# Will this change to a Trainium2 kernel pass its check?

The kernel runs 3 model parts in a row (electra, cnx2, lstm) on the 8 cores of one Trainium2 chip. It is written with Tile and Bass and kept as a source tree under src/, which a build step joins into one file. The check builds it, runs it in the instruction-level simulator with the race detector on, and compares the outputs with a reference. The source before the change passes.

## The change

~~~diff
--- a/src/cnx2/loads.py
+++ b/src/cnx2/loads.py
@@ -11,8 +11,8 @@
     env.stream.load(w.rows.loads())
     w.up, w.down = env.tile(f"c_wup{b}", [128, KT, HALF], BF16), env.tile(f"c_wdn{b}", [128, MT, D], BF16)
     up, down = I("w_up").rearrange("(k p) n -> p k n", p=128), I("w_down").rearrange("(k p) n -> p k n", p=128)
-    env.stream.load([(w.up, w.up[:, k, :], up[:, k, :]) for k in range(KT)])
-    env.stream.load([(w.down, w.down[:, k:k + 2, :], down[:, k:k + 2, :]) for k in range(0, MT, 2)])
+    env.stream.load([(w.up, w.up[:, k, s], up[:, k, s]) for k in range(KT) for s in (slice(0, HALF // 2), slice(HALF // 2, HALF))])
+    env.stream.load([(w.down, w.down[:, k, :], down[:, k, :]) for k in range(MT)])
     return w
 def columns(env, b, w):
     w.rows.columns(env.tile(f"c_cols{b}", [128, w.rows.n], F32), plan.VECS)
--- a/src/cnx2/window.py
+++ b/src/cnx2/window.py
@@ -21,13 +21,15 @@
         for side, flag in ((LEFT, HAS_LEFT), (RIGHT, HAS_RIGHT)):
             nc.gpsimd.tensor_scalar(out=t[:, :, side], in0=t[:, :, side], scalar1=env.c.scalar(flag), scalar2=None, op0=ALU.mult)
     return t
-def add_own(env, x, po, s):
+def add_own(env, x, po):
     for k in range(KT):
-        env.nc.vector.tensor_tensor(out=x[:, k, s], in0=x[:, k, s], in1=po[:, k, s], op=ALU.add)
-def next_window(env, x, pr):
-    win = env.tile("c_win1", [128, KT, WINDOW], BF16)
+        env.nc.vector.tensor_tensor(out=x[:, k, MID], in0=x[:, k, MID], in1=po[:, k, MID], op=ALU.add)
+def next_window(env, x, po, pr):
+    add, win = env.nc.vector.tensor_tensor, env.tile("c_win1", [128, KT, WINDOW], BF16)
+    for side in (LEFT, RIGHT):
+        add(out=x[:, :, side], in0=x[:, :, side], in1=po[:, :, side], op=ALU.add)
     for k in range(KT):
-        env.nc.vector.tensor_tensor(out=win[:, k, :], in0=x[:, k, :], in1=pr[:, k, :], op=ALU.add)
+        add(out=win[:, k, :], in0=x[:, k, :], in1=pr[:, k, :], op=ALU.add)
     return win
 def output(env, x, pr):
     out = env.tile("c_x2", [128, KT, PAIR], BF16)
--- a/src/electra/attend.py
+++ b/src/electra/attend.py
@@ -3,12 +3,11 @@
 from src.common.norms import transposes
 from src.electra import plan
 from src.electra.config import E, KT, SCALE, TOKENS, TT
-ORDER = (0, 1, 2, 3, 4)
 FIRST = 384
 def tile_of_x(env, w, xT, a):
-    tp = env.bank(plan.TURN[ORDER.index(a) % 2], [128, KT, 128], BF16, f"e_xtp{a}")
+    tp = env.bank(plan.TURN[a % 2], [128, KT, 128], BF16, f"e_xtp{a}")
     transposes(env.nc, tp, w.x[a][:], 128, KT, env.c.eye)
-    copy = env.nc.scalar.copy if a in (2, 3) else env.nc.vector.tensor_copy
+    copy = env.nc.scalar.copy if a % 2 else env.nc.vector.tensor_copy
     copy(out=xT[:, :, 128 * a:128 * a + 128], in_=tp[:])
 def queries(env, w):
     nc, pick = env.nc, env.c.eye[0:2, 0:1].broadcast_to([2, 128])
@@ -18,13 +17,14 @@
     def project(a):
         y, at = banks[a // 3], 128 * (a % 3)
         chain(nc, y[:, at:at + 128], [(w.first[:], pick)] + [(w.wqk[:, k, :], xT[:, k, 128 * a:128 * a + 128]) for k in range(KT)])
-    for i, a in enumerate(ORDER):
+    for a in range(TT):
         tile_of_x(env, w, xT, a)
-        if i:
-            project(ORDER[i - 1])
+        if a >= 2:
+            project(a - 2)
     nc.vector.tensor_scalar(out=qT[:, 0:FIRST], in0=banks[0][0:E, :], scalar1=SCALE, scalar2=None, op0=ALU.mult)
     nc.vector.tensor_copy(out=kT[:, 0:FIRST], in_=banks[0][E:2 * E, :])
-    project(ORDER[-1])
+    project(TT - 2)
+    project(TT - 1)
     nc.scalar.mul(out=qT[:, FIRST:], in_=banks[1][0:E, :], mul=SCALE)
     nc.scalar.copy(out=kT[:, FIRST:], in_=banks[1][E:2 * E, :])
     return xT, qT, kT
--- a/src/electra/loads.py
+++ b/src/electra/loads.py
@@ -14,12 +14,11 @@
     proj = lambda n: I(n).rearrange("(k p) e -> p k e", p=128)
     row = lambda n: I(n).rearrange("(o n) -> o n", o=1)
     x = [(t, t[:], I("x")[128 * a:128 * a + 128, :]) for a, t in enumerate(w.x)]
-    for a in (0, 2, 4):
+    load([(w.wqk, w.wqk[:, :, E * j:E * j + E], proj(f"w_{n}")) for j, n in enumerate("qk")], queue=nc.scalar)
+    for a in (0, 1, 2, 4):
         load([x[a]])
-    for a in (1, 3):
-        load([x[a]], queue=nc.scalar)
-    load([(w.wqk, w.wqk[:, :, E * j:E * j + E], proj(f"w_{n}")) for j, n in enumerate("qk")], queue=nc.scalar)
-    load([(w.wv, w.wv[:], proj("w_v"))])
+    load([x[3]], queue=nc.scalar)
+    load([(w.wv, w.wv[:], proj("w_v"))], queue=nc.scalar)
     nc.gpsimd.memset(w.first[:], 0.0)
     load([(w.first, w.first[0:1, 0:E], row("b_q")), (w.first, w.first[0:1, E:2 * E], row("b_k")), (w.first, w.first[1:2, 0:E], row("b_v"))], queue=nc.gpsimd)
     return w
@@ -30,12 +29,12 @@
     w.rows = Rows(env, "e_rows", [(n, I(n)) for n in (*NORMS, "b_o", "b_up", "b_down")])
     load, up, down = env.stream.load, I("w_up").rearrange("(k p) n -> p k n", p=128), I("w_down").rearrange("(k p) n -> p k n", p=128)
     load([(w.wo, w.wo[16 * r:16 * r + 16, :, :], I("w_o")[64 * r:64 * r + 64, :].rearrange("(k p) n -> p k n", p=16)) for r in range(8)])
-    load([(w.wup, w.wup[:, k, :], up[:, k, :]) for k in range(KT)])
     load(w.rows.loads())
+    load([(w.wup, w.wup[:, k, s], up[:, k, s]) for k in range(KT) for s in (slice(0, HID // 2), slice(HID // 2, HID))])
     pid = env.c.rank()
     load([(w.xr, w.xr[0:LOW, :], I("x")[bass.ds(pid * LOW, LOW), :]), (w.xr, w.xr[LOW:OWN, :], I("x")[bass.ds(pid * HIGH + SPLIT, HIGH), :])])
     env.c.per_core(env.stream)
-    load([(w.wdn, w.wdn[:, k:k + 4, :], down[:, k:k + 4, :]) for k in range(0, HT, 4)])
+    load([(w.wdn, w.wdn[:, k:k + 2, :], down[:, k:k + 2, :]) for k in range(0, HT, 2)])
 def vectors(env, w):
     nc = env.nc
     w.rows.columns(env.tile("e_cols", [128, w.rows.n], F32), plan.VECS)
--- a/src/electra/mix.py
+++ b/src/electra/mix.py
@@ -36,11 +36,12 @@
     nc, m, out = env.nc, Mix(env, qT, kT), env.tile("e_mix", [E, HEADS, OWN], BF16)
     m.scores(0)
     m.exponentials(0)
+    m.scores(1)
     val = values(env, w, xT)
     mp = [env.bank(b, [128, n], F32, f"e_mp{b}") for b, n in zip(plan.MIX, (SPLIT, TOKENS - SPLIT))]
     for a in range(TT):
-        m.scores(a + 1)
         m.exponentials(a + 1)
+        m.scores(a + 2)
         m.turn(a)
         if a:
             m.values(mp[0] if a <= 2 else Shifted(mp[1]), val, a - 1)
--- a/src/schedule.py
+++ b/src/schedule.py
@@ -1,6 +1,5 @@
 from concourse import mybir
 from src.cnx2 import conv, down, grn, hand as c_hand, loads as c_loads, up, window
-from src.cnx2.config import MID, WINDOW
 from src.common import exchange
 from src.common.arena import Arena
 from src.common.consts import Consts, SLOTS
@@ -13,7 +12,7 @@
 from src.shared import Shared
 EXP, SQRT, SIGMOID = (getattr(mybir.ActivationFunctionType, n) for n in ("Exp", "Sqrt", "Sigmoid"))
 def electra(env, w, wc, sh):
-    env.fill.warm(6, e_plan.WARM)
+    env.fill.warm(9, e_plan.WARM)
     mixed = mix.mix(env, w, *attend.queries(env, w))
     mix.to_tokens(env, mixed, sh.mixK)
     env.preload(SQRT)
@@ -21,7 +20,7 @@
     c_loads.columns(env, 0, wc)
     c_loads.diagonals(env, 0, wc)
     env.fill("dve", 20)
-    env.fill.warm(5, e_plan.WARM)
+    env.fill.warm(9, e_plan.WARM)
     x1T, x1 = proj.attention_output(env, w, sh.mixK)
     yT, v, rn = e_hand.finish(env, w, ffn.up(env, w, x1T), x1)
     window.fill(env, yT, sh.win)
@@ -32,9 +31,8 @@
     x = window.residual(env, b, w, x, halo=b == 0)
     hid, ss = up.up(env, b, w, h)
     grn.share(env, ss, sh.ss[b])
-    env.fill("grn wait")
-    env.fill("dve", 22)
-    env.fill.warm(10, c_plan.WARM)
+    env.fill("dve", 12)
+    env.fill.warm(8, c_plan.WARM)
     grn.scale(env, hid, grn.factor(env, b, w, sh.ss[b]))
     down.down(env, b, w, hid, sh.po[b])
     return x
@@ -43,14 +41,14 @@
     c_loads.diagonals(env, 1, w[1])
     x = block(env, 0, w[0], sh.win, sh.win, sh)
     down.merge(env, sh.po[0], sh.pr[0], halo=True)
-    window.add_own(env, x, sh.po[0], slice(0, WINDOW))
-    env.fill("dve")
-    env.fill.warm(10, c_plan.WARM)
-    win = window.next_window(env, x, sh.pr[0])
+    window.add_own(env, x, sh.po[0])
+    env.fill("dve", 12)
+    env.fill.warm(8, c_plan.WARM)
+    win = window.next_window(env, x, sh.po[0], sh.pr[0])
     window.keep(env, x, sh.pr[0])
     x = block(env, 1, w[1], win, x, sh)
     down.merge(env, sh.po[1], sh.pr[1], halo=False)
-    window.add_own(env, x, sh.po[1], MID)
+    window.add_own(env, x, sh.po[1])
     s0, cell = start.start(env, wl)
     l_loads.split(env, wl)
     env.preload(SIGMOID)
@@ -75,7 +73,7 @@
             e_hand.store(env, sh.lo, sh.hi)
             wl = l_loads.gates(env)
             l_loads.post(env, wl)
-            env.fill.add("grn wait", lambda: l_loads.selector(env, wl))
+            l_loads.selector(env, wl)
             x2, s0, cell = cnx2(env, wc, wl, sh)
             c_hand.collect(env, c_hand.rows(env, x2), sh.y1c)
             c_hand.store(env, sh.y1c)
~~~

## Review

The diff changes the counts and arguments of many calls in src/schedule.py, drops the fill named "grn wait" and calls l_loads.selector directly. This look, which follows from those hunks, asks what order of calls and which arguments surround them in src/schedule.py.

~~~text
$ cat -n src/schedule.py | sed -n '1,80p'
1	from concourse import mybir
2	from src.cnx2 import conv, down, grn, hand as c_hand, loads as c_loads, up, window
3	from src.cnx2.config import MID, WINDOW
4	from src.common import exchange
5	from src.common.arena import Arena
6	from src.common.consts import Consts, SLOTS
7	from src.common.env import Env
8	from src.common.fill import Fill
9	from src.common.stream import Stream
10	from src.electra import attend, ffn, hand as e_hand, loads as e_loads, mix, plan as e_plan, proj
11	from src.cnx2 import plan as c_plan
12	from src.lstm import loads as l_loads, plan as l_plan, recur, start
13	from src.shared import Shared
14	EXP, SQRT, SIGMOID = (getattr(mybir.ActivationFunctionType, n) for n in ("Exp", "Sqrt", "Sigmoid"))
15	def electra(env, w, wc, sh):
16	    env.fill.warm(6, e_plan.WARM)
17	    mixed = mix.mix(env, w, *attend.queries(env, w))
18	    mix.to_tokens(env, mixed, sh.mixK)
19	    env.preload(SQRT)
20	    e_loads.vectors(env, w)
21	    c_loads.columns(env, 0, wc)
22	    c_loads.diagonals(env, 0, wc)
23	    env.fill("dve", 20)
24	    env.fill.warm(5, e_plan.WARM)
25	    x1T, x1 = proj.attention_output(env, w, sh.mixK)
26	    yT, v, rn = e_hand.finish(env, w, ffn.up(env, w, x1T), x1)
27	    window.fill(env, yT, sh.win)
28	    e_hand.collect(env, e_hand.rows(env, w, v, rn), sh.lo, sh.hi)
29	    env.fill.warm(8, e_plan.WARM)
30	def block(env, b, w, win, x, sh):
31	    h = conv.norm(env, b, w, conv.conv(env, b, w, win))
32	    x = window.residual(env, b, w, x, halo=b == 0)
33	    hid, ss = up.up(env, b, w, h)
34	    grn.share(env, ss, sh.ss[b])
35	    env.fill("grn wait")
36	    env.fill("dve", 22)
37	    env.fill.warm(10, c_plan.WARM)
38	    grn.scale(env, hid, grn.factor(env, b, w, sh.ss[b]))
39	    down.down(env, b, w, hid, sh.po[b])
40	    return x
41	def cnx2(env, w, wl, sh):
42	    c_loads.columns(env, 1, w[1])
43	    c_loads.diagonals(env, 1, w[1])
44	    x = block(env, 0, w[0], sh.win, sh.win, sh)
45	    down.merge(env, sh.po[0], sh.pr[0], halo=True)
46	    window.add_own(env, x, sh.po[0], slice(0, WINDOW))
47	    env.fill("dve")
48	    env.fill.warm(10, c_plan.WARM)
49	    win = window.next_window(env, x, sh.pr[0])
50	    window.keep(env, x, sh.pr[0])
51	    x = block(env, 1, w[1], win, x, sh)
52	    down.merge(env, sh.po[1], sh.pr[1], halo=False)
53	    window.add_own(env, x, sh.po[1], MID)
54	    s0, cell = start.start(env, wl)
55	    l_loads.split(env, wl)
56	    env.preload(SIGMOID)
57	    x2 = window.output(env, x, sh.pr[1])
58	    c_hand.publish(env, x2, sh.xT)
59	    return x2, s0, cell
60	def run(tc, ins, outs):
61	    nc = tc.nc
62	    with tc.sbuf_pool(name="arena", bufs=1) as sbuf, tc.psum_pool(name="banks", bufs=1) as psum, tc.manual_schedule():
63	        arena = Arena(sbuf, psum, [*SLOTS, *e_plan.SLOTS, *c_plan.SLOTS, *l_plan.SLOTS])
64	        env = Env(tc, nc, ins, outs, arena, Stream(tc))
65	        env.fill = Fill(env)
66	        env.c = Consts(nc, arena)
67	        env.preload(EXP)
68	        we = e_loads.first(env)
69	        sh = Shared(env)
70	        with exchange.opened(tc, sh.all(), 12) as env.ex:
71	            e_loads.second(env, we)
72	            wc = [c_loads.load(env, b) for b in range(2)]
73	            electra(env, we, wc[0], sh)
74	            env.c.selectors()
75	            e_hand.store(env, sh.lo, sh.hi)
76	            wl = l_loads.gates(env)
77	            l_loads.post(env, wl)
78	            env.fill.add("grn wait", lambda: l_loads.selector(env, wl))
79	            x2, s0, cell = cnx2(env, wc, wl, sh)
80	            c_hand.collect(env, c_hand.rows(env, x2), sh.y1c)
~~~

src/schedule.py:46-50 show add_own before a dve fill and the warm call, with next_window and keep after; line 35 runs the "grn wait" fill and line 37 warms with c_plan.WARM. This look, from env.fill at line 65, asks what a fill queues and runs, and what fill("dve", n) does when fewer items remain.

~~~text
$ cat -n src/common/fill.py | sed -n '1,50p'
1	from collections import deque
2	from src.common.consts import F32
3	class Fill:
4	    def __init__(self, env):
5	        self.env, self.queues, self.n = env, {}, 0
6	    def add(self, queue, piece):
7	        self.queues.setdefault(queue, deque()).append(piece)
8	    def __call__(self, queue, n=1000):
9	        q = self.queues.get(queue, ())
10	        for _ in range(min(n, len(q))):
11	            q.popleft()()
12	    def warm(self, n, bank):
13	        c, nc = self.env.c, self.env.nc
14	        t = self.env.bank(bank, [128, 512], F32, "warm")
15	        for _ in range(n):
16	            nc.tensor.matmul(out=t[:], lhsT=c.eye[:], rhs=c.ones[:], start=True, stop=True)
~~~

Fill is defined in a module imported at src/schedule.py:8. This grep, from the fill calls in the diff, asks which lines of src add work to a fill, call one, warm, or concern the selector.

~~~text
$ grep -rnE 'fill\b|selector|WARM|\.keep\(|add_own|next_window' src
src/electra/hand.py:8:    env.fill("dve")
src/electra/hand.py:9:    env.fill.warm(6, plan.WARM)
src/electra/plan.py:28:VECS, SPREAD, WARM = 1, (4, 5, 6, 7), 0
src/cnx2/window.py:4:def fill(env, yT, win):
src/cnx2/window.py:24:def add_own(env, x, po, s):
src/cnx2/window.py:27:def next_window(env, x, pr):
src/cnx2/plan.py:18:CONV, NORM, UP, GRN, DOWN, VECS, ROWS, WARM = (0, 1), (2, 3), (4, 5, 6), 7, (0, 1), 3, 2, 3
src/cnx2/loads.py:27:            env.fill.add("dve", lambda k=k, j=j: one(k, j))
src/schedule.py:8:from src.common.fill import Fill
src/schedule.py:16:    env.fill.warm(6, e_plan.WARM)
src/schedule.py:23:    env.fill("dve", 20)
src/schedule.py:24:    env.fill.warm(5, e_plan.WARM)
src/schedule.py:27:    window.fill(env, yT, sh.win)
src/schedule.py:29:    env.fill.warm(8, e_plan.WARM)
src/schedule.py:35:    env.fill("grn wait")
src/schedule.py:36:    env.fill("dve", 22)
src/schedule.py:37:    env.fill.warm(10, c_plan.WARM)
src/schedule.py:46:    window.add_own(env, x, sh.po[0], slice(0, WINDOW))
src/schedule.py:47:    env.fill("dve")
src/schedule.py:48:    env.fill.warm(10, c_plan.WARM)
src/schedule.py:49:    win = window.next_window(env, x, sh.pr[0])
src/schedule.py:50:    window.keep(env, x, sh.pr[0])
src/schedule.py:53:    window.add_own(env, x, sh.po[1], MID)
src/schedule.py:65:        env.fill = Fill(env)
src/schedule.py:74:            env.c.selectors()
src/schedule.py:78:            env.fill.add("grn wait", lambda: l_loads.selector(env, wl))
src/common/consts.py:32:                                fill=0.0, base=0, channel_multiplier=1)
src/common/consts.py:46:    def selectors(self):
src/common/env.py:13:    fill: Any = None
src/lstm/loads.py:41:def selector(env, w):
~~~

The fill lines show that a dve item is added at src/cnx2/loads.py:27 and that a call without n drains up to 1000, where the diff now asks 12 and 12. This look asks how many items each diagonals call adds and what each writes.

~~~text
$ cat -n src/cnx2/loads.py | sed -n '1,30p'
1	from src.common.consts import ALU, BF16, F32
2	from src.common.vecs import Rows
3	from src.cnx2 import plan
4	from src.cnx2.config import D, HALF, KT, MT, TAPS
5	class Block:
6	    pass
7	def load(env, b):
8	    w, I = Block(), lambda n: env.ins[f"cnx2_{n}{b}"]
9	    vectors = [("taps", I("taps").rearrange("j d -> (j d)"))] + [(n, I(n)) for n in ("grn", "g_a", "b_a", "b_down", "ls", "b_up")]
10	    w.rows = Rows(env, f"c_rows{b}", vectors)
11	    env.stream.load(w.rows.loads())
12	    w.up, w.down = env.tile(f"c_wup{b}", [128, KT, HALF], BF16), env.tile(f"c_wdn{b}", [128, MT, D], BF16)
13	    up, down = I("w_up").rearrange("(k p) n -> p k n", p=128), I("w_down").rearrange("(k p) n -> p k n", p=128)
14	    env.stream.load([(w.up, w.up[:, k, :], up[:, k, :]) for k in range(KT)])
15	    env.stream.load([(w.down, w.down[:, k:k + 2, :], down[:, k:k + 2, :]) for k in range(0, MT, 2)])
16	    return w
17	def columns(env, b, w):
18	    w.rows.columns(env.tile(f"c_cols{b}", [128, w.rows.n], F32), plan.VECS)
19	    w.bl = env.tile(f"c_bl{b}", [128, KT], F32)
20	    env.nc.gpsimd.tensor_tensor(out=w.bl[:], in0=w.rows.col("b_down", KT), in1=w.rows.col("ls", KT), op=ALU.mult)
21	def diagonals(env, b, w):
22	    w.diag = env.tile(f"c_diag{b}", [128, KT, TAPS, 128], BF16)
23	    def one(k, j):
24	        env.nc.vector.tensor_scalar(out=w.diag[:, k, j, :], in0=env.c.eye[:], scalar1=w.rows.col("taps", i=j * KT + k), scalar2=None, op0=ALU.mult)
25	    for k in range(KT):
26	        for j in range(TAPS):
27	            env.fill.add("dve", lambda k=k, j=j: one(k, j))
~~~

The grep shows one drain of dve items at src/electra/hand.py:8 besides those of src/schedule.py. This look, from w.diag, set by diagonals in src/cnx2/loads.py, asks in src/cnx2/conv.py what the convolution reads and over which taps it loops.

~~~text
$ cat -n src/cnx2/conv.py | sed -n '1,50p'
1	from src.common.consts import BF16, F32
2	from src.common.mm import chain
3	from src.common.norms import RowNorm, turn_affine
4	from src.cnx2 import plan
5	from src.cnx2.config import D, EPS, KT, PAIR, SKIP, SOURCE, TAPS
6	HALVES = 2
7	def conv(env, b, w, win):
8	    out = []
9	    for half in range(HALVES):
10	        u = env.bank(plan.CONV[half], [128, 384], F32, f"c{b}_u{half}")
11	        for i in range(3):
12	            k = 3 * half + i
13	            chain(env.nc, u[0:PAIR, 128 * i:128 * i + 128], [(win[:, SOURCE[b][k], SKIP + j:SKIP + j + PAIR], w.diag[:, k, j, :]) for j in range(TAPS)])
14	        out.append(u[0:PAIR, :])
15	    return out
16	def norm(env, b, w, u):
17	    nc = env.nc
18	    z, h = env.tile(f"c_z{b}", [PAIR, D], BF16), env.tile(f"c_h{b}", [128, KT, PAIR], BF16)
19	    rn = RowNorm(nc, env.c, env.tile(f"c_n{b}", [128, 32], F32), PAIR, EPS)
20	    rn.stats(u)
21	    rn.shift()
22	    rn.by_dve(z[:, 0:384], u[0])
23	    rn.by_act(z[:, 384:768], u[1])
24	    turn_affine(env, plan.NORM, h, z[:], PAIR, KT, w.rows.col("g_a", KT), w.rows.col("b_a", KT), f"c{b}_n")
25	    return h
~~~

src/cnx2/loads.py:25-27 show KT times TAPS dve items per block, each writing one matrix of w.diag, and src/cnx2/conv.py:13 reads w.diag for each k and each of TAPS taps. This grep, from those names, asks what values KT and TAPS hold.

~~~text
$ grep -rnE 'TAPS|KT\b.*=|SOURCE|WINDOW|LEFT|RIGHT|MID|SKIP|^PAIR|D, |MT,' src/cnx2
src/cnx2/down.py:5:from src.cnx2.config import FIRST, KT, LAST, LEFT, MID, MT, PAIR, RIGHT
src/cnx2/down.py:17:                nc.scalar.activation(out=po[:, m, MID], in_=y[:, i, :], func=ACT.Copy, scale=ls[:, m:m + 1])
src/cnx2/down.py:19:                nc.vector.tensor_scalar(out=po[:, m, MID], in0=y[:, i, :], scalar1=ls[:, m:m + 1], scalar2=None, op0=ALU.mult)
src/cnx2/down.py:22:        p, out = r // 2, [(r ^ 1, [(pr[:, k, MID], po[:, k, MID]) for k in range(KT)])]
src/cnx2/down.py:24:        for q, theirs, mine in ((p - 1, RIGHT, FIRST), (p + 1, LEFT, LAST)):
src/cnx2/grn.py:4:from src.cnx2.config import GRN_EPS, HID, MT
src/cnx2/grn.py:19:    nc.vector.tensor_scalar(out=den, in0=tot[:], scalar1=1.0 / HID, scalar2=GRN_EPS, op0=ALU.mult, op1=ALU.add)
src/cnx2/config.py:1:TOKENS, D, HID, TAPS, BLOCKS = 384, 768, 3072, 7, 2
src/cnx2/config.py:2:KT = D // 128
src/cnx2/config.py:5:PAIR, HALO = 96, 4
src/cnx2/config.py:6:SKIP = HALO - TAPS // 2
src/cnx2/config.py:7:WINDOW = PAIR + 2 * HALO
src/cnx2/config.py:8:MID, LEFT, RIGHT = slice(HALO, HALO + PAIR), slice(0, HALO), slice(HALO + PAIR, WINDOW)
src/cnx2/config.py:11:SOURCE = ((0, 1, 2, 3, 0, 1), (0, 1, 2, 3, 4, 5))
src/cnx2/hand.py:3:from src.cnx2.config import D, KT, PAIR
src/cnx2/window.py:1:from src.common.consts import ALU, BF16, F32, LEFT as HAS_LEFT, RIGHT as HAS_RIGHT
src/cnx2/window.py:2:from src.cnx2.config import HALO, KT, LEFT, MID, PAIR, RIGHT, SOURCE, WINDOW
src/cnx2/window.py:10:            out += [(t, [(win[:, k, RIGHT], yT[:, k, LOW:LOW + HALO]) for k in range(E_KT)]) for t in (r - 2, r - 1)]
src/cnx2/window.py:12:            out += [(t, [(win[:, k, LEFT], yT[:, k, OWN - HALO:OWN]) for k in range(E_KT)]) for t in (r + 1, r + 2)]
src/cnx2/window.py:16:    nc, t = env.nc, env.tile(f"c_x{b}", [128, KT, WINDOW], F32)
src/cnx2/window.py:17:    s = slice(0, WINDOW) if halo else MID
src/cnx2/window.py:19:        nc.gpsimd.tensor_scalar(out=t[:, k, s], in0=x[:, SOURCE[b][k], s], scalar1=w.bl[:, k:k + 1], scalar2=None, op0=ALU.add)
src/cnx2/window.py:21:        for side, flag in ((LEFT, HAS_LEFT), (RIGHT, HAS_RIGHT)):
src/cnx2/window.py:28:    win = env.tile("c_win1", [128, KT, WINDOW], BF16)
src/cnx2/window.py:35:        env.nc.vector.tensor_tensor(out=out[:, k, :], in0=x[:, k, MID], in1=pr[:, k, MID], op=ALU.add)
src/cnx2/window.py:39:        env.nc.gpsimd.tensor_tensor(out=x[:, k, MID], in0=x[:, k, MID], in1=pr[:, k, MID], op=ALU.add)
src/cnx2/conv.py:5:from src.cnx2.config import D, EPS, KT, PAIR, SKIP, SOURCE, TAPS
src/cnx2/conv.py:13:            chain(env.nc, u[0:PAIR, 128 * i:128 * i + 128], [(win[:, SOURCE[b][k], SKIP + j:SKIP + j + PAIR], w.diag[:, k, j, :]) for j in range(TAPS)])
src/cnx2/up.py:5:from src.cnx2.config import KT, MT, PAIR
src/cnx2/up.py:10:    hid, ss, junk = env.tile(f"c_hid{b}", [128, MT, PAIR], BF16), env.tile(f"c_ss{b}", [128, MT], F32), env.tile(f"c_junk{b}", [128, PAIR], BF16)
src/cnx2/loads.py:4:from src.cnx2.config import D, HALF, KT, MT, TAPS
src/cnx2/loads.py:12:    w.up, w.down = env.tile(f"c_wup{b}", [128, KT, HALF], BF16), env.tile(f"c_wdn{b}", [128, MT, D], BF16)
src/cnx2/loads.py:15:    env.stream.load([(w.down, w.down[:, k:k + 2, :], down[:, k:k + 2, :]) for k in range(0, MT, 2)])
src/cnx2/loads.py:20:    env.nc.gpsimd.tensor_tensor(out=w.bl[:], in0=w.rows.col("b_down", KT), in1=w.rows.col("ls", KT), op=ALU.mult)
src/cnx2/loads.py:22:    w.diag = env.tile(f"c_diag{b}", [128, KT, TAPS, 128], BF16)
src/cnx2/loads.py:24:        env.nc.vector.tensor_scalar(out=w.diag[:, k, j, :], in0=env.c.eye[:], scalar1=w.rows.col("taps", i=j * KT + k), scalar2=None, op0=ALU.mult)
src/cnx2/loads.py:26:        for j in range(TAPS):
~~~

The grep of fill calls also pointed to src/electra/hand.py:8; this look asks whether block 0's items are emptied there before block 1's are added.

~~~text
$ cat -n src/electra/hand.py | sed -n '1,50p'
1	from src.common.consts import BF16, F32
2	from src.common.norms import affine_rows
3	from src.electra import plan
4	from src.electra.config import D, HIGH, HT, KT, LOW, OWN, SPLIT
5	from src.electra.proj import Project, norm
6	def finish(env, w, hid, x1):
7	    y = Project(env, plan.DOWN, w.rows, "b_down", "e_y2").add(hid, w.wdn, range(HT))
8	    env.fill("dve")
9	    env.fill.warm(6, plan.WARM)
10	    yT = env.tile("e_yT", [128, KT, OWN], BF16)
11	    v, rn = norm(env, 2, y, x1[:], plan.NORM2, w.rows.col("g_m", KT), w.rows.col("b_m", KT), yT)
12	    return yT, v, rn
13	def rows(env, w, v, rn):
14	    zf, y0 = env.tile("e_zf", [OWN, D], F32), env.tile("e_y0", [OWN, D], BF16)
15	    rn.by_dve(zf[:], v[:], env.nc.gpsimd)
16	    affine_rows(env.nc.gpsimd, zf[:], zf[:], w.spread["g_m"][:], w.spread["b_m"][:])
17	    env.nc.gpsimd.tensor_copy(out=y0[:], in_=zf[:])
18	    return y0
19	def collect(env, y0, lo, hi):
20	    def routes(r):
21	        a, b = 32 * (r % 4), 48 * (r % 2)
22	        return [(0, [(lo[a:a + LOW, r // 4, :], y0[0:LOW, :]), (hi[b:b + HIGH, r // 2, :], y0[LOW:OWN, :])])]
23	    env.ex.send(routes, lambda r: [lo[:], hi[:]])
24	def store(env, lo, hi):
25	    out = env.outs[0]
26	    env.nc.sync.dma_start(out=out[0:SPLIT, :].rearrange("(i p) d -> p i d", p=128), in_=lo[:])
27	    env.nc.sync.dma_start(out=out[SPLIT:, :].rearrange("(i p) d -> p i d", p=96), in_=hi[:])
~~~

src/cnx2/config.py:1-2 give TAPS 7 and KT 768/128 = 6, so 42 items per block; src/schedule.py:23 drains 20 of block 0's and src/electra/hand.py:8 the other 22. Block 1 then gets 12 + 12 = 24 before its conv, leaving 18. Other hazards open include banks and order in electra's mix. This look, from the hunk of src/electra/mix.py, asks which banks scores(1) and scores(a + 2) take and how their bounds are kept.

~~~text
$ cat -n src/electra/mix.py | sed -n '1,60p'
1	from src.common.consts import BF16, F32
2	from src.common.mm import chain
3	from src.common.norms import transposes
4	from src.common.softmax import divide, exponentials
5	from src.electra import plan
6	from src.electra.attend import values
7	from src.electra.config import E, HEADS, HIGH, KT, LOW, OWN, SPLIT, TOKENS, TT
8	EVAC_ON_ACT = (0, 2, 4)
9	class Mix:
10	    def __init__(self, env, qT, kT):
11	        self.env, self.qT, self.kT = env, qT, kT
12	        self.pT, self.sm = env.tile("e_pT", [128, TT, TOKENS], BF16), env.tile("e_sm", [128, 16], F32)
13	        self.p = [env.tile(f"e_p{a}", [128, TOKENS], BF16) for a in range(TT)]
14	        self.s = [None] * TT
15	    def cols(self, a):
16	        return self.sm[:, 3 * a:3 * a + 3]
17	    def scores(self, a):
18	        if a >= TT:
19	            return
20	        s = self.s[a] = self.env.bank(plan.SCORES[a % 2], [128, TOKENS], F32, f"e_s{a}")
21	        for lo, hi in ((0, 512), (512, TOKENS)):
22	            chain(self.env.nc, s[:, lo:hi], [(self.qT[:, 128 * a:128 * a + 128], self.kT[:, lo:hi])])
23	    def exponentials(self, a):
24	        if a < TT:
25	            exponentials(self.env.nc, self.p[a][:], self.s[a][:], self.cols(a))
26	    def turn(self, a):
27	        nc = self.env.nc
28	        divide(nc, self.p[a][:], self.cols(a))
29	        tp = self.env.bank(plan.TURN[a % 2], [128, TT, 128], BF16, f"e_ptp{a}")
30	        transposes(nc, tp, self.p[a][:], 128, TT, self.env.c.eye)
31	        (nc.scalar.copy if a in EVAC_ON_ACT else nc.vector.tensor_copy)(out=self.pT[:, :, 128 * a:128 * a + 128], in_=tp[:])
32	    def values(self, mp, val, a):
33	        t = slice(128 * a, 128 * a + 128)
34	        chain(self.env.nc, mp[0:E, t], [(val[:, b, :], self.pT[:, b, t]) for b in range(TT)])
35	def mix(env, w, xT, qT, kT):
36	    nc, m, out = env.nc, Mix(env, qT, kT), env.tile("e_mix", [E, HEADS, OWN], BF16)
37	    m.scores(0)
38	    m.exponentials(0)
39	    val = values(env, w, xT)
40	    mp = [env.bank(b, [128, n], F32, f"e_mp{b}") for b, n in zip(plan.MIX, (SPLIT, TOKENS - SPLIT))]
41	    for a in range(TT):
42	        m.scores(a + 1)
43	        m.exponentials(a + 1)
44	        m.turn(a)
45	        if a:
46	            m.values(mp[0] if a <= 2 else Shifted(mp[1]), val, a - 1)
47	        if a == 2:
48	            nc.scalar.copy(out=out[:, :, 0:LOW], in_=mp[0][0:E, :].rearrange("p (s j) -> p s j", j=LOW))
49	    m.values(Shifted(mp[1]), val, TT - 1)
50	    nc.vector.tensor_copy(out=out[:, :, LOW:OWN], in_=mp[1][0:E, :].rearrange("p (s j) -> p s j", j=HIGH))
51	    return out
52	class Shifted:
53	    def __init__(self, t):
54	        self.t = t
55	    def __getitem__(self, at):
56	        p, c = at
57	        return self.t[p, c.start - SPLIT:c.stop - SPLIT]
58	def to_tokens(env, mixed, mixK):
59	    env.ex.scatter(mixK[:], mixed[:], "R (k p) S c -> S (R p) k c", k=KT)
~~~

This look, from plan.MIX and plan.TURN in the hunks of src/electra, asks which PSUM banks and slots src/electra/plan.py assigns to scores, turns, values and mix.

~~~text
$ cat -n src/electra/plan.py | sed -n '1,40p'
1	from src.common.arena import Slot
2	from src.electra.config import TT
3	SLOTS = [
4	    *(Slot(f"e_in{a}", 1024, "load", "attend") for a in range(TT)),
5	    Slot("e_wqk", 1024, "load", "attend"), Slot("e_wv", 512, "load", "attend"), Slot("e_first", 256, "load", "attend"),
6	    Slot("e_xT", 5120, "load", "attend"),
7	    Slot("e_rows", 256, "load", "ffn"), Slot("e_cols", 192, "load", "hand"),
8	    Slot("e_mixK", 640, "load", "proj"),
9	    Slot("e_y0lo", 2048, "load", "down0"), Slot("e_y0hi", 4096, "load", "down0"),
10	    Slot("e_xr", 1024, "load", "proj"), Slot("e_wo", 4096, "load", "proj"),
11	    Slot("e_wup", 16384, "load", "ffn"), Slot("e_wdn", 16384, "load", "ffn"),
12	    *(Slot(f"e_s{n}", 1024, "load", "hand") for n in ("g_a", "b_a", "g_m", "b_m")),
13	    Slot("e_qT", 1280, "attend", "mix"), Slot("e_kT", 1280, "attend", "mix"), Slot("e_val", 640, "attend", "mix"),
14	    *(Slot(f"e_p{a}", 1280, "attend", "mix") for a in range(TT)),
15	    Slot("e_pT", 6400, "attend", "mix"), Slot("e_sm", 64, "attend", "mix"),
16	    Slot("e_mix", 1280, "mix", "proj"),
17	    Slot("e_v1", 2048, "proj", "ffn"), Slot("e_z1", 1024, "proj", "ffn"), Slot("e_x1T", 640, "proj", "ffn"),
18	    Slot("e_x1", 2048, "proj", "ffn"), Slot("e_n1", 64, "proj", "ffn"),
19	    Slot("e_hid", 2560, "ffn", "ffn"),
20	    Slot("e_v2", 2048, "hand", "conv0"), Slot("e_z2", 1024, "hand", "conv0"), Slot("e_yT", 640, "hand", "conv0"),
21	    Slot("e_zf", 2048, "hand", "conv0"), Slot("e_y0", 1024, "hand", "up0"), Slot("e_n2", 64, "hand", "conv0"),
22	]
23	TURN = (0, 1)
24	QK = (2, 3)
25	V = 2
26	SCORES = (4, 6)
27	MIX = (2, 3)
28	VECS, SPREAD, WARM = 1, (4, 5, 6, 7), 0
29	PROJ, NORM1, UP, DOWN, NORM2 = 4, (5, 6), (7, 0, 1), 2, (3, 4)
~~~

The 18 matrices left over of block 1 would be read by its conv. This grep, from env.tile and c_diag in src/cnx2/loads.py:22, asks where that slot lies and how a bank or tile is obtained.

~~~text
$ grep -rnE 'c_diag|def tile|def bank|c_win1|c_x[{0-9]|\.tile\(.*name|release|"diag' src
src/main.py:7:def tile_stack_electra_cnx2_lstm_kernel(tc, ins, outs):
src/electra/attend.py:8:def tile_of_x(env, w, xT, a):
src/cnx2/window.py:16:    nc, t = env.nc, env.tile(f"c_x{b}", [128, KT, WINDOW], F32)
src/cnx2/window.py:28:    win = env.tile("c_win1", [128, KT, WINDOW], BF16)
src/cnx2/window.py:33:    out = env.tile("c_x2", [128, KT, PAIR], BF16)
src/cnx2/plan.py:10:        Slot(f"c_diag{_b}", 10752, "load", f"conv{_b}"),
src/cnx2/plan.py:15:        Slot(f"c_x{_b}", 2496, f"conv{_b}", f"down{_b}"),
src/cnx2/plan.py:17:SLOTS += [Slot("c_win1", 1248, "down0", "conv1"), Slot("c_x2", 1152, "down1", "recur"), Slot("c_y1", 1536, "pass", "recur")]
src/cnx2/loads.py:22:    w.diag = env.tile(f"c_diag{b}", [128, KT, TAPS, 128], BF16)
src/common/arena.py:36:    def tile(self, name, shape, dtype):
src/common/arena.py:39:        return self.sbuf.tile(list(shape), dtype, name=name, tag=name, offset=self.where[name])
src/common/arena.py:40:    def bank(self, bank, shape, dtype, name):
src/common/arena.py:43:        return self.psum.tile(list(shape), dtype, name=name, tag=f"{name}_{self.n_banks}", offset=bank * BANK)
src/common/vecs.py:9:        self.t = env.tile(name, [n, 128], BF16)
src/common/env.py:16:    def tile(self, name, shape, dtype):
src/common/env.py:17:        return self.arena.tile(name, shape, dtype)
src/common/env.py:18:    def bank(self, bank, shape, dtype, name):
~~~

SCORES (4, 6) and TURN (0, 1) share no bank start with each other or with QK and MIX, which are both (2, 3), and e_s tiles of 640 F32 take 2560 bytes. src/cnx2/plan.py:10 gives c_diag its own slot from load to conv. This look, from src/common/arena.py:36-43, asks whether a tile is filled or checked when taken, and how stages decide placement.

~~~text
$ cat -n src/common/arena.py | sed -n '1,50p'
1	from dataclasses import dataclass
2	STAGES = ("load", "attend", "mix", "proj", "ffn", "hand", "conv0", "up0", "down0", "conv1", "up1", "down1", "pass", "recur", "tail", "end")
3	ALIGN, LIMIT = 64, 208 * 1024
4	BANK = 2048
5	@dataclass(frozen=True)
6	class Slot:
7	    name: str
8	    nbytes: int
9	    first: str
10	    last: str
11	    @property
12	    def life(self):
13	        return STAGES.index(self.first), STAGES.index(self.last)
14	def place(slots):
15	    placed, where = [], {}
16	    for s in slots:
17	        assert s.name not in where, f"two slots {s.name}"
18	        a, b = s.life
19	        size = -(-s.nbytes // ALIGN) * ALIGN
20	        busy = sorted((o, o + n) for o, n, (x, y) in placed if x <= b and a <= y)
21	        at = 0
22	        for lo, hi in busy:
23	            if at + size <= lo:
24	                break
25	            at = max(at, hi)
26	        assert at + size <= LIMIT, f"{s.name}: no room for {size} bytes from {s.first} to {s.last}"
27	        placed.append((at, size, (a, b)))
28	        where[s.name] = at
29	    return where
30	class Arena:
31	    def __init__(self, sbuf, psum, slots):
32	        self.sbuf, self.psum = sbuf, psum
33	        self.slots = {s.name: s for s in slots}
34	        self.where = place(slots)
35	        self.n_banks = 0
36	    def tile(self, name, shape, dtype):
37	        n = nbytes(shape, dtype)
38	        assert n <= self.slots[name].nbytes, f"{name}: {n} bytes in a slot of {self.slots[name].nbytes}"
39	        return self.sbuf.tile(list(shape), dtype, name=name, tag=name, offset=self.where[name])
40	    def bank(self, bank, shape, dtype, name):
41	        assert nbytes(shape, dtype) + bank * BANK <= 8 * BANK, name
42	        self.n_banks += 1
43	        return self.psum.tile(list(shape), dtype, name=name, tag=f"{name}_{self.n_banks}", offset=bank * BANK)
44	def nbytes(shape, dtype):
45	    n = 2 if "16" in str(dtype) else 4
46	    for d in shape[1:]:
47	        n *= d
48	    return n
~~~

This grep, from the tiles taken through sbuf.tile, asks how the library treats a read of an unwritten or uninitialized part of a tile.

~~~text
$ grep -rnE '[Uu]ninit|unwritten|never written|before (it is |being )?writ|read.before.write|poison' lib/concourse
(library or docs, not printed)
~~~

src/common/arena.py:36-39 show that a tile is taken at its offset with no fill; the library grep pointed to an uninitialized-read option at timeline_sim.py:176 and poisoned memory in bass_interp.py, without showing the path this run takes. With 42 items, 24 drained and 18 left, does the check stop at block 1's conv with a bad read?

## Verdict

1. The change drains 12 dve items in block (was 22) and 12 in cnx2 between the blocks (was all, up to 1000).
2. Items: src/cnx2/loads.py:25-27 queue KT * TAPS = 6 * 7 = 42 per block (config.py:1-2). Block 0's are drained by schedule.py:23 (20) and src/electra/hand.py:8 (the other 22). Block 1's are queued at schedule.py:43.
3. Before: 22 in block 0, then the other 20 at schedule.py:47, so 42 before block 1. Now: 12 + 12 = 24, leaving 18. Items run k first, so k 0-2 have all 21, k 3 has j 0-2, and j 3-6 of k 3 with k 4-5 are missing: 4 + 14 = 18.
4. src/cnx2/conv.py:13 reads w.diag for six k and seven j in block 1. Twelve of the 18 come after that conv, six never. arena.py:36-39 fills nothing, so the read meets unwritten SBUF. This likely fires and weighs most.
5. PSUM in mix: SCORES (4, 6) hold 2560 bytes each, TURN (0, 1), MIX (2, 3) start apart; scores(a + 2) follows exponentials(a) on the same bank in program order. No fault was seen; the V tile and Tile's waits were not read.
6. Open: DMA queue order and split loads, the selector moved before cnx2, and late diag writes against slots placed in up1. Each is likely harmless. How the simulator reports the read was not read; a bad read is likely.

Forecast: bad read.

## The check

~~~text
tile_stack_electra_cnx2_lstm.py: 40 modules, 1240 lines
E   concourse.bass_interp.WorkerFailure: Worker process crashed during simulation: 1 (exit code 1), 2 (exit code 1), 3 (exit code 1), 4 (exit code 1), 5 (exit code 1), 6 (exit code 1), 7 (exit code 1), 8 (exit code 1)
E   Worker 1 raised RuntimeError: Attempt to read data for sbuf tensor c_diag1_1310 (id: 87) accessed memory that's uninitialized [len(self.mem_ids) = 187]
E   caused by RuntimeError: in instruction I-1947: OpDebugInfo(OpDebugInfoData { op_name: None, tensorizer_id: None, filename: Some("tile_stack_electra_cnx2_lstm.py"), lineno: Some(226), bass_funcname: Some("common_mm__chain"), kernel_name: Some("test_tile_stack_electra_cnx2_lstm:timed_kernel"), 
E   (The other workers' errors are in this exception's `raised`, and on stderr.)
1 failed
~~~

## Finding the cause

The run answered yes to the last question: each of workers 1 to 8 failed, and worker 1's message names an uninitialized read of c_diag1 in a chain. That matches the 18 items left undrained. What does the check report once the call between the blocks drains the dve queue completely again?

Worker 1's message names an uninitialized read of SBUF tensor c_diag1 in common_mm__chain. src/cnx2/loads.py:25-27 queue 6 * 7 = 42 dve items for block 1, one diagonal matrix each, and src/common/fill.py:8-11 runs at most n of them. The changed src/schedule.py drains 12 in block 0 and 12 between the blocks, 24 before block 1, where the old file drained 22 and then the remaining 20. Eighteen matrices, j 3-6 of k 3 and all of k 4 and 5, are thus unwritten when src/cnx2/conv.py:13 multiplies with all 42. The line that set it off is the fill after add_own in cnx2, changed from env.fill("dve") to env.fill("dve", 12). Draining the rest there restores the write before the read and keeps the smaller first portion of 12.

~~~diff
--- a/src/schedule.py
+++ b/src/schedule.py
@@ -42,7 +42,7 @@
     x = block(env, 0, w[0], sh.win, sh.win, sh)
     down.merge(env, sh.po[0], sh.pr[0], halo=True)
     window.add_own(env, x, sh.po[0])
-    env.fill("dve", 12)
+    env.fill("dve")
     env.fill.warm(8, c_plan.WARM)
     win = window.next_window(env, x, sh.po[0], sh.pr[0])
     window.keep(env, x, sh.pr[0])
~~~

The remaining 30 items run before block 1, so all 42 matrices of c_diag1 are written before its conv, and the uninitialized read should disappear. The check likely passes; the DMA queue order and the moved selector were not read and are the remaining risk.

~~~text
tile_stack_electra_cnx2_lstm.py: 40 modules, 1240 lines
Relative error of output 0 in the simulator: 2.967e-03
Relative error of output 1 in the simulator: 4.979e-03
Relative error of output 2 in the simulator: 6.088e-03
1 passed
~~~

## Why

src/cnx2/loads.py:25-27 queue one dve item per matrix of w.diag, 6 * 7 = 42 for block 1, and src/common/fill.py:8-11 run no more than n of them per call. The change drained 12 in block 0 and 12 between the blocks, so 18 matrices were unwritten when src/cnx2/conv.py:13 came to read all 42 in block 1. The run of the changed kernel stopped on an uninitialized read of c_diag1 in common_mm__chain. With only the second call put back to env.fill("dve"), and the first left at 12, the check passed. To carry away: the kernel failed when the drains ahead of block 1's conv added up to 24 of its 42 queued items, and it held when they added up to 42, whether split 22 and 20, as before the change, or 12 and 30.

Read before the verdict: src/schedule.py:1-80, src/common/fill.py:1-50, src/cnx2/loads.py:1-30, src/cnx2/conv.py:1-50, src/electra/hand.py:1-50, src/electra/mix.py:1-60, src/electra/plan.py:1-40, src/common/arena.py:1-50.
